# Will this change to a Trainium2 kernel pass its check?

The kernel runs 3 model parts in a row (vith, minicpm2, bitnet) on the 8 cores of one Trainium2 chip. It is written with Tile and Bass and kept as a source tree under src/, which a build step joins into one file. The check builds it, runs it in the instruction-level simulator with the race detector on, and compares the outputs with a reference. The source before the change passes.

## The change

~~~diff
--- a/src/common/stream.py
+++ b/src/common/stream.py
@@ -1,5 +1,5 @@
 from src.common.section import section
-RING = 4
+RING = 6
 class Load:
     def __init__(self, name, src, stage, view=lambda t: t[:], cut=1):
         self.name, self.src, self.stage, self.view, self.cut = name, src, stage, view, cut
@@ -36,11 +36,13 @@
         for _ in range(count):
             with section(self.k, f"load_{self.issued}"):
                 self._issue()
-    def beside(self, count):
+    def beside(self, count, each=1):
         k = self.k
-        for _ in range(count):
+        while count > 0:
             if k.pe.count:
                 k.nc.sync.wait_ge(k.pe.sem, k.pe.count)
-            self._issue()
+            for _ in range(min(each, count)):
+                self._issue()
+            count -= each
             yield
 
--- a/src/schedule.py
+++ b/src/schedule.py
@@ -26,26 +26,26 @@
     weave(k, "warm_start", warm(k, 3, 1, 8))
 def _vith(k, stream):
     k.stage = "v_qkv"
-    weave(k, "v_qkv0", v_qkv.run(k, V0), (stream.beside(6), 0, 1))
-    weave(k, "v_qkv1", v_qkv.run(k, V1), (stream.beside(6), 0, 1))
+    weave(k, "v_qkv0", v_qkv.run(k, V0), (stream.beside(8, 2), 0, 1))
+    weave(k, "v_qkv1", v_qkv.run(k, V1), (stream.beside(9, 2), 0, 1))
     weave(k, "m_tables", m_tables.turn(k))
     weave(k, "b_tables", b_tables.build(k))
     k.stage = "v_attn"
-    weave(k, "v_attn0", v_attention.run(k, V0), (stream.beside(6), 0, 1), (warm(k, 0, 6, 3), 0, 1))
+    weave(k, "v_attn0", v_attention.run(k, V0), (stream.beside(10, 2), 0, 1), (warm(k, 0, 6, 3), 0, 1))
     weave(k, "v_oproj0", v_oproj.run(k, V0))
     v_oproj.share(k, V0)
-    weave(k, "v_attn1", v_attention.run(k, V1), (stream.beside(2), 0, 1), (warm(k, 0, 6, 3), 0, 1))
+    weave(k, "v_attn1", v_attention.run(k, V1), (stream.beside(8, 2), 0, 1), (warm(k, 0, 6, 3), 0, 1))
     weave(k, "v_norm0", v_norms.second(k, V0), (v_oproj.run(k, V1, banks=(0, 1, 3, 4)), 0, 1))
     v_norms.share(k, V0)
     v_oproj.share(k, V1)
     weave(k, "b_keys", b_cache.turns(k, [(lo, min(60, lo + 8), 3 + i % 5, i % 2 == 0) for i, lo in enumerate(range(0, 60, 8))]), (m_mlp.clear(k), 4, 1))
     k.stage = "v_mlp"
-    weave(k, "v_up0", v_mlp.up(k, V0, banks=(0, 1, 3, 4, 5), lag=4), (v_norms.second(k, V1), 1, 1), (stream.beside(6), 0, 1))
+    weave(k, "v_up0", v_mlp.up(k, V0, banks=(0, 1, 3, 4, 5), lag=4), (v_norms.second(k, V1), 1, 1))
     v_norms.share(k, V1)
-    weave(k, "v_down0", v_mlp.down(k, V0), (stream.beside(3), 0, 1))
+    weave(k, "v_down0", v_mlp.down(k, V0))
     v_oproj.share(k, V0)
-    weave(k, "v_up1", v_mlp.up(k, V1), (stream.beside(4), 0, 1))
-    weave(k, "v_down1", v_mlp.down(k, V1, every=5), (_v0_to_m(k), 0, 1), (stream.beside(2), 0, 1))
+    weave(k, "v_up1", v_mlp.up(k, V1))
+    weave(k, "v_down1", v_mlp.down(k, V1, every=5), (_v0_to_m(k), 2, 1))
     m_norms.share(k, A)
     m_norms.share(k, B)
     v_oproj.share(k, V1)
@@ -59,26 +59,26 @@
 def _minicpm2(k, stream):
     k.stage = "m_ab"
     weave(k, "m_qkva", warm(k, 3, 1, 8), (m_qkv.run(k, A), 0, 1), (m_norms.keep_input(k, A), 0, 1))
-    weave(k, "m_attna", m_attention.run(k, A), (m_qkv.run(k, B), 0, 1), (stream.beside(5), 0, 1))
+    weave(k, "m_attna", m_attention.run(k, A), (m_qkv.run(k, B), 0, 1), (stream.beside(8, 2), 0, 1), (v_output.turn(k, V0, (2, 2)), 0, 1))
+    v_output.store(k, V0)
     weave(k, "m_oproja", m_oproj.run(k, A))
     m_oproj.share(k, A)
-    weave(k, "m_firstc", _v1_to_m(k), (stream.beside(2), 0, 1), (m_norms.keep_input(k, B), 3, 1))
+    weave(k, "m_firstc", _v1_to_m(k), (m_norms.keep_input(k, B), 3, 1))
     m_norms.share(k, C)
     weave(k, "m_attnb0", m_attention.run(k, B, (0,)), (warm(k, 0, 4, 2), 0, 1))
     weave(k, "m_norm2a", m_norms.second(k, A), (m_norms.keep_input(k, C), 2, 1))
     m_norms.share(k, A)
-    weave(k, "m_attnb1", m_attention.run(k, B, (1,)), (v_output.turn(k, V0, (1, 2)), 0, 1), (warm(k, 0, 4, 3), 0, 1))
-    v_output.store(k, V0)
-    weave(k, "m_gatea", m_mlp.gate_up(k, A, every=12, lag=1), (m_attention.run(k, B, (2,)), 0, 1), (stream.beside(6), 0, 1))
+    weave(k, "m_attnb1", m_attention.run(k, B, (1,)), (v_output.turn(k, V1, (1, 2)), 0, 1), (warm(k, 0, 4, 3), 0, 1))
+    v_output.store(k, V1)
+    weave(k, "m_gatea", m_mlp.gate_up(k, A, every=12, lag=1), (m_attention.run(k, B, (2,)), 0, 1), (stream.beside(5), 0, 1))
     weave(k, "m_downa", m_mlp.down(k, A))
     m_oproj.share(k, A)
     weave(k, "m_oprojb", m_oproj.run(k, B, banks=(0, 1, 3, 4)))
     m_oproj.share(k, B)
-    weave(k, "m_qkvc", m_qkv.run(k, C), (v_output.turn(k, V1, (6, 7)), 0, 1))
+    weave(k, "m_qkvc", m_qkv.run(k, C))
     k.stage = "m_c"
     weave(k, "b_first", _a_to_bitnet(k))
     b_norms.share(k)
-    v_output.store(k, V1)
     weave(k, "m_attnc0", m_attention.run(k, C, (0,)), (m_output.turn(k, A, (1, 2)), 0, 1), (warm(k, 0, 4, 3), 0, 1))
 def _a_to_bitnet(k):
     yield from m_output.finish(k, A)
@@ -110,19 +110,19 @@
     b_norms.share(k)
     m_oproj.share(k, B)
     weave(k, "m_gatec0", m_mlp.gate_up(k, C, 0, 2, every=12), (stream.beside(4), 0, 1))
-    weave(k, "b_gate", b_mlp.gate(k), (stream.beside(4), 0, 1))
-    weave(k, "b_up", b_mlp.up(k), (m_output.finish(k, B), 1, 1))
+    weave(k, "m_finb", m_output.finish(k, B))
+    weave(k, "b_gate", b_mlp.gate(k), (m_output.turn(k, B, (6, 7)), 1, 1), (stream.beside(4), 0, 1))
+    m_output.store(k, B)
+    weave(k, "b_up", b_mlp.up(k))
     b_mlp.share(k)
     v_output.to_dram(k)
-    m_output.to_dram(k, A)
+    m_output.to_dram(k, A, B)
     k.stage = "tail"
-    weave(k, "m_gatec1", m_mlp.gate_up(k, C, 2, 4, every=12), (m_output.turn(k, B, (6, 7)), 0, 1))
+    weave(k, "m_gatec1", m_mlp.gate_up(k, C, 2, 4, every=12))
     weave(k, "b_down", b_down.run(k))
     b_down.store(k)
     weave(k, "m_downc", m_mlp.down(k, C, banks=(0, 1, 3, 4)))
     m_oproj.share(k, C)
-    m_output.store(k, B)
-    m_output.to_dram(k, B)
     weave(k, "m_finc", m_output.finish(k, C))
     weave(k, "m_rowsc", m_output.turn(k, C, (6, 7)))
     m_output.store_last(k, C)
--- a/src/vith/plan.py
+++ b/src/vith/plan.py
@@ -38,7 +38,7 @@
         (f"v_part{_n}", (128, CORES, TILES * _w), BF16, "v_attn", "v_mlp" if _p is V0 else "m_ab"),
         (f"v_rs{_n}", (128, CORES, TILES * _w), BF16, "start", "v_mlp" if _p is V0 else "m_ab"),
         (f"v_hid{_n}", (128, HID_TILES, _p.count), BF16, "v_mlp", "v_mlp"),
-        (f"v_y{_n}", (128, TILES, _w), BF16, "v_mlp", "m_ab" if _p is V0 else "m_c"),
+        (f"v_y{_n}", (128, TILES, _w), BF16, "v_mlp", "m_ab"),
     ]
 def _rows(name, p=128):
     return lambda k: k.ins[name][:, :].rearrange("(t p) m -> p t m", p=p)
~~~

## Review

The diff raises RING from 4 to 6 in src/common/stream.py and lets beside issue two loads after one wait. From that hunk: what does RING size, and what does _issue wait on before it overwrites a ring slot?

~~~text
$ cat -n src/common/stream.py | sed -n '1,60p'
1	from src.common.section import section
2	RING = 4
3	class Load:
4	    def __init__(self, name, src, stage, view=lambda t: t[:], cut=1):
5	        self.name, self.src, self.stage, self.view, self.cut = name, src, stage, view, cut
6	    def pieces(self):
7	        return [(self, i) for i in range(self.cut)]
8	    def operands(self, k, i):
9	        dst, src = self.view(k.sb[self.name]), self.src(k)
10	        if self.cut == 1:
11	            return dst, src
12	        n = dst.shape[1]
13	        lo, hi = i * n // self.cut, (i + 1) * n // self.cut
14	        return dst[:, lo:hi], src[:, lo:hi]
15	class Stream:
16	    def __init__(self, k, loads, stages):
17	        self.k, self.stages = k, stages
18	        self.queue = [piece for load in loads for piece in load.pieces()]
19	        self.issued, self.counts = 0, {}
20	        self.ring = [k.tc.alloc_semaphore(f"load{i}") for i in range(RING)]
21	    def _issue(self):
22	        k, (load, i) = self.k, self.queue.pop(0)
23	        assert self.stages.index(load.stage) <= self.stages.index(k.stage), f"{load.name} is not due in {k.stage}"
24	        if self.counts.get("section") is not k.done:
25	            self.counts = {"section": k.done}
26	        slot = self.issued % RING
27	        sem, before = self.ring[slot], self.counts.get(slot, 0)
28	        if before:
29	            k.nc.sync.wait_ge(sem, before)
30	        dst, src = load.operands(k, i)
31	        k.nc.sync.dma_start(dst, src).then_inc(sem, 16)
32	        self.counts[slot] = before + 16
33	        k.done.setdefault((sem, before + 16), []).append(k.sb[load.name][:])
34	        self.issued += 1
35	    def now(self, count):
36	        for _ in range(count):
37	            with section(self.k, f"load_{self.issued}"):
38	                self._issue()
39	    def beside(self, count):
40	        k = self.k
41	        for _ in range(count):
42	            if k.pe.count:
43	                k.nc.sync.wait_ge(k.pe.sem, k.pe.count)
44	            self._issue()
45	            yield
~~~

The ring sizes semaphores, not bytes: lines 26-32 wait for the slot's earlier count within a section, and line 23 asserts that a load's stage is due. Lines 43-44 show a wait on k.pe before a load. From the schedule hunks: how do the stages, sections and loads follow each other in src/schedule.py?

~~~text
$ cat -n src/schedule.py | sed -n '1,80p'
1	from src.bitnet import cache as b_cache, down as b_down, mix as b_mix, mlp as b_mlp, norms as b_norms, oproj as b_oproj, qkv as b_qkv, rope as b_rope, scores as b_scores, tables as b_tables
2	from src.common import consts, vectors
3	from src.common.matmul import warm
4	from src.common.parts import A, B, C, V0, V1
5	from src.common.section import weave
6	from src.minicpm2 import attention as m_attention, mlp as m_mlp, norms as m_norms, oproj as m_oproj, output as m_output, qkv as m_qkv, tables as m_tables
7	from src.vith import attention as v_attention, embed, mlp as v_mlp, norms as v_norms, oproj as v_oproj, output as v_output, qkv as v_qkv
8	STAGES = ["start", "v_qkv", "v_attn", "v_mlp", "m_ab", "m_c", "b_attn", "b_oproj", "b_mlp", "tail", "end"]
9	def _start(k, stream):
10	    embed.load(k)
11	    embed.load_vectors(k)
12	    weave(k, "vectors_clear", vectors.clear(k))
13	    consts.build(k)
14	    stream.now(3)
15	    vectors.load(k)
16	    weave(k, "embed", embed.turn(k))
17	    for half in (V0, V1):
18	        weave(k, f"v_first{half.name}", v_norms.first(k, half))
19	        v_norms.share(k, half)
20	    m_tables.load(k, k.nc.sync)
21	    b_tables.load(k, k.nc.sync)
22	    m_tables.build(k)
23	    weave(k, "vectors", vectors.turn(k, 3))
24	    for half in (V0, V1):
25	        weave(k, f"v_bias{half.name}", v_norms.add_bias(k, half, "vith_b_o"))
26	    weave(k, "warm_start", warm(k, 3, 1, 8))
27	def _vith(k, stream):
28	    k.stage = "v_qkv"
29	    weave(k, "v_qkv0", v_qkv.run(k, V0), (stream.beside(6), 0, 1))
30	    weave(k, "v_qkv1", v_qkv.run(k, V1), (stream.beside(6), 0, 1))
31	    weave(k, "m_tables", m_tables.turn(k))
32	    weave(k, "b_tables", b_tables.build(k))
33	    k.stage = "v_attn"
34	    weave(k, "v_attn0", v_attention.run(k, V0), (stream.beside(6), 0, 1), (warm(k, 0, 6, 3), 0, 1))
35	    weave(k, "v_oproj0", v_oproj.run(k, V0))
36	    v_oproj.share(k, V0)
37	    weave(k, "v_attn1", v_attention.run(k, V1), (stream.beside(2), 0, 1), (warm(k, 0, 6, 3), 0, 1))
38	    weave(k, "v_norm0", v_norms.second(k, V0), (v_oproj.run(k, V1, banks=(0, 1, 3, 4)), 0, 1))
39	    v_norms.share(k, V0)
40	    v_oproj.share(k, V1)
41	    weave(k, "b_keys", b_cache.turns(k, [(lo, min(60, lo + 8), 3 + i % 5, i % 2 == 0) for i, lo in enumerate(range(0, 60, 8))]), (m_mlp.clear(k), 4, 1))
42	    k.stage = "v_mlp"
43	    weave(k, "v_up0", v_mlp.up(k, V0, banks=(0, 1, 3, 4, 5), lag=4), (v_norms.second(k, V1), 1, 1), (stream.beside(6), 0, 1))
44	    v_norms.share(k, V1)
45	    weave(k, "v_down0", v_mlp.down(k, V0), (stream.beside(3), 0, 1))
46	    v_oproj.share(k, V0)
47	    weave(k, "v_up1", v_mlp.up(k, V1), (stream.beside(4), 0, 1))
48	    weave(k, "v_down1", v_mlp.down(k, V1, every=5), (_v0_to_m(k), 0, 1), (stream.beside(2), 0, 1))
49	    m_norms.share(k, A)
50	    m_norms.share(k, B)
51	    v_oproj.share(k, V1)
52	def _v0_to_m(k):
53	    yield from v_output.finish(k, V0)
54	    for part in (A, B):
55	        yield from m_norms.first(k, part, k.dve.count)
56	def _v1_to_m(k):
57	    yield from v_output.finish(k, V1)
58	    yield from m_norms.first(k, C, k.dve.count)
59	def _minicpm2(k, stream):
60	    k.stage = "m_ab"
61	    weave(k, "m_qkva", warm(k, 3, 1, 8), (m_qkv.run(k, A), 0, 1), (m_norms.keep_input(k, A), 0, 1))
62	    weave(k, "m_attna", m_attention.run(k, A), (m_qkv.run(k, B), 0, 1), (stream.beside(5), 0, 1))
63	    weave(k, "m_oproja", m_oproj.run(k, A))
64	    m_oproj.share(k, A)
65	    weave(k, "m_firstc", _v1_to_m(k), (stream.beside(2), 0, 1), (m_norms.keep_input(k, B), 3, 1))
66	    m_norms.share(k, C)
67	    weave(k, "m_attnb0", m_attention.run(k, B, (0,)), (warm(k, 0, 4, 2), 0, 1))
68	    weave(k, "m_norm2a", m_norms.second(k, A), (m_norms.keep_input(k, C), 2, 1))
69	    m_norms.share(k, A)
70	    weave(k, "m_attnb1", m_attention.run(k, B, (1,)), (v_output.turn(k, V0, (1, 2)), 0, 1), (warm(k, 0, 4, 3), 0, 1))
71	    v_output.store(k, V0)
72	    weave(k, "m_gatea", m_mlp.gate_up(k, A, every=12, lag=1), (m_attention.run(k, B, (2,)), 0, 1), (stream.beside(6), 0, 1))
73	    weave(k, "m_downa", m_mlp.down(k, A))
74	    m_oproj.share(k, A)
75	    weave(k, "m_oprojb", m_oproj.run(k, B, banks=(0, 1, 3, 4)))
76	    m_oproj.share(k, B)
77	    weave(k, "m_qkvc", m_qkv.run(k, C), (v_output.turn(k, V1, (6, 7)), 0, 1))
78	    k.stage = "m_c"
79	    weave(k, "b_first", _a_to_bitnet(k))
80	    b_norms.share(k)
~~~

Lines 42-48 show fifteen loads issued under stage v_mlp that the change moves ahead of k.stage = "v_mlp" (line 42), and lines 70-77 show where v_output.turn runs today for V0 and V1, and where V0's rows are stored (line 71). The diff moves turn for V0 into m_attna with banks (2, 2). What do turn, finish and store in src/vith/output.py touch?

~~~text
$ cat -n src/vith/output.py | sed -n '1,60p'
1	from src.common import exchange, norm, residual, rows
2	from src.common.parts import A, B, C, V0
3	from src.vith.config import WIDTH
4	def _rows(k, part):
5	    return k.sb[f"rows{part.name}"][:, 0:WIDTH]
6	def finish(k, part):
7	    n = part.name
8	    yield from residual.add(k, k.sb[f"v_x{n}"][:], k.sb[f"v_rs{n}"][:], norm.BANK, copy16=k.sb[f"v_y{n}"][:], keep=False)
9	def turn(k, part, banks):
10	    yield from rows.turn(k, _rows(k, part), k.sb[f"v_y{part.name}"][:], banks)
11	def store(k, part):
12	    exchange.rows_everywhere(k, k.dram["v_out"][:, :], _rows(k, part), (A, B) if part is V0 else (C,))
13	def to_dram(k):
14	    k.nc.sync.dma_start(k.outs[0][:, :], k.dram["v_out"][:, :], cond=k.is_rank0)
~~~

In src/vith/output.py, line 10 hands the banks pair and the tiles rows and v_y to rows.turn, and line 12 stores the rows through exchange.rows_everywhere. The import on line 1 points to src/common/rows.py. With both banks equal to 2, what orders a second turn's write of the bank after the copy out of it?

~~~text
$ cat -n src/common/rows.py | sed -n '1,40p'
1	from src.common.section import wait
2	def turn(k, out, y, banks):
3	    nc, tiles, n = k.nc, y.shape[1], y.shape[2]
4	    for i, (b, lo) in enumerate(zip(banks, range(0, tiles, 8))):
5	        w = min(8, tiles - lo)
6	        ps = k.bank16(b, n, w * 128)
7	        for t in range(w):
8	            tr = nc.tensor.transpose(ps[:, t * 128 : (t + 1) * 128], y[:, lo + t, :], k.sb["ident"][:])
9	        v = k.pe.mark(tr)
10	        name, line, engine, copy = ("act", k.act, nc.scalar, nc.scalar.copy) if i % 2 == 0 else ("dve", k.dve, nc.vector, nc.vector.tensor_copy)
11	        wait(engine, k.pe, v)
12	        line.mark(copy(out[:, lo * 128 : (lo + w) * 128], ps))
13	        k.finish(pe=["ident", b, *k.named(y)], **{name: [b, *k.named(out)]})
14	        yield
~~~

In rows.turn the transposes of line 8 carry no wait for the copy of line 12, so banks (2, 2) give a hazard on bank 2 if V0 has more than 8 tiles. The import on line 1 points to src/common/section.py. Do section and weave there order two uses of one bank inside a section, and what do the weave numbers mean?

~~~text
$ cat -n src/common/section.py | sed -n '1,70p'
1	from contextlib import contextmanager
2	SETS = 3
3	class Line:
4	    def __init__(self, tc, name):
5	        self.sem, self.count = tc.alloc_semaphore(name), 0
6	    def mark(self, inst):
7	        inst.then_inc(self.sem, 1)
8	        self.count += 1
9	        return self.count
10	def wait(engine, line, count):
11	    if count:
12	        engine.wait_ge(line.sem, count)
13	class Lines:
14	    def __init__(self, tc):
15	        self.sets = [{n: Line(tc, f"{n}{i}") for n in ("pe", "act", "dve", "pool")} for i in range(SETS)]
16	        self.turn = 0
17	    def next(self):
18	        self.turn += 1
19	        lines = self.sets[self.turn % SETS]
20	        for line in lines.values():
21	            line.count = 0
22	        return lines
23	@contextmanager
24	def section(k, name):
25	    lines = k.lines.next()
26	    k.pe, k.act, k.dve, k.pool = (lines[n] for n in ("pe", "act", "dve", "pool"))
27	    k.done = {}
28	    with k.tc.tile_critical(name=name, done=k.done):
29	        yield
30	        for line in lines.values():
31	            if line.count:
32	                k.done.setdefault((line.sem, line.count), [])
33	def weave(k, name, main, *others):
34	    with section(k, name):
35	        for i, _ in enumerate(main):
36	            for stage, first, every in others:
37	                if i >= first and (i - first) % every == 0:
38	                    next(stage, None)
39	        for stage, _, _ in others:
40	            for _ in stage:
41	                pass
~~~

Section.py shows a section as one tile_critical (lines 24-32), and weave steps each companion after a main step from its first number on (lines 35-38). So turn's two steps follow m_attention steps 0 and 1. From the m_attna hunk: which banks does m_attention.run use, and does the tensor engine wait there on act?

~~~text
$ cat -n src/minicpm2/attention.py | sed -n '1,75p'
1	from src.common import attention
2	from src.common.section import wait
3	from src.minicpm2.config import DIM, HEADS, PART_TILES, TILE_SIZES, TILE_STARTS
4	def _operands(sb, j):
5	    if j == 0:
6	        return sb["m_q01"][0:64, :], sb["m_kq"][0:64, :]
7	    return (sb["m_q01"] if j == 1 else sb["m_kq"])[64:128, :], sb["m_k2"][64:128, :]
8	def _score(k, j, at, rows):
9	    sb, pe, end = k.sb, k.nc.tensor, at + rows
10	    q, key = _operands(sb, j)
11	    def go(ps):
12	        pe.matmul(ps, lhsT=q[:, at:end], rhs=key[:, 0:end], start=True, stop=False)
13	        return pe.matmul(ps[:, at:end], lhsT=sb["ident"][0:rows, 0:rows], rhs=sb["causal"][0:rows, 0:rows], start=False, stop=True)
14	    return go
15	def _mix(k, part, j):
16	    sb, nc, n = k.sb, k.nc, part.name
17	    row = 64 if j == 1 else 0
18	    def go(bank):
19	        ps = k.bank(bank, DIM, part.count, row0=row)
20	        last = PART_TILES[n][-1]
21	        for c in range(last + 1):
22	            rows, lo = TILE_SIZES[c], max(0, TILE_STARTS[c] - part.first)
23	            mm = nc.tensor.matmul(ps[:, lo:], lhsT=sb["m_v"][0:rows, c, :], rhs=sb[f"m_pt{n}"][0:rows, j, c, lo:], start=c == 0, stop=c == last)
24	        wait(nc.vector, k.pe, k.pe.mark(mm))
25	        return k.dve, k.dve.mark(nc.vector.tensor_copy(sb[f"m_mix{2 if j == 2 else '01'}{n}"][row : row + DIM, :], ps))
26	    return go
27	def run(k, part, heads=range(HEADS)):
28	    sb, n = k.sb, part.name
29	    units, mixes = [], {}
30	    for j in heads:
31	        for i in PART_TILES[n]:
32	            at, rows = TILE_STARTS[i], TILE_SIZES[i]
33	            store = sb[f"m_pt{n}"][:, j, 0 : i + 1, at - part.first : at - part.first + rows]
34	            units.append(attention.Unit(rows, at + rows, _score(k, j, at, rows), TILE_STARTS[0 : i + 1], store))
35	        mixes[len(units) - 1] = _mix(k, part, j)
36	    if 2 in heads:
37	        k.dve.mark(k.nc.vector.memset(sb[f"m_mix2{n}"][64:128, :], 0.0))
38	    yield from attention.run(k, units, sb["m_p"], sb["m_stat"], mixes, by_act=lambda u: u % 2 == 0)
39	    banks, names = attention.banks(units), [f"m_pt{n}", "m_p", "m_stat"]
40	    k.finish(
41	        pe=[*banks, *names, *(["m_q01"] if set(heads) - {2} else []), *(["m_kq"] if set(heads) - {1} else []), *(["m_k2"] if set(heads) - {0} else []), "m_v", "ident", "causal"],
42	        act=[*banks, *names],
43	        dve=[*banks, *names, *[f"m_mix{m}{n}" for m in ("01", "2") if set(heads) & ({0, 1} if m == "01" else {2})]],
44	    )
45	    yield
~~~

In minicpm2/attention.py line 38 defers the order of banks and waits to src/common/attention.py, and lines 40-44 release its banks at the end. Reading on there: which banks do the units hold, which wait does the tensor engine make on act or dve at step 0 and 1, and may bank 2 be in use?

~~~text
$ cat -n src/common/attention.py | sed -n '1,75p'
1	from src.common.hw import ALU, FN, X
2	from src.common.section import wait
3	S_BANKS, T_BANKS = (3, 4, 5), (6, 7)
4	RING = 3
5	def banks(units):
6	    return (*S_BANKS[: len(units)], *T_BANKS[: len(units)])
7	class Unit:
8	    def __init__(self, rows, keys, score, starts, store):
9	        self.rows, self.keys, self.score, self.starts, self.store = rows, keys, score, starts, store
10	def run(k, units, p_ring, stat, mixes, by_act):
11	    pe, dve, act = k.nc.tensor, k.nc.vector, k.nc.scalar
12	    n = len(units)
13	    scored, peaked, exped, normed, turned, stored = ({} for _ in range(6))
14	    free = {}
15	    ident = k.sb["ident"]
16	    def score(u):
17	        unit = units[u]
18	        if u - 3 in exped:
19	            wait(pe, k.act, exped[u - 3])
20	        scored[u] = k.pe.mark(unit.score(k.bank(S_BANKS[u % 3], unit.rows, unit.keys)))
21	    def peak(u):
22	        unit, st = units[u], stat[0 : units[u].rows, u, :]
23	        ps = k.bank(S_BANKS[u % 3], unit.rows, unit.keys)
24	        wait(dve, k.pe, scored[u])
25	        peaked[u] = k.dve.mark(dve.reduce_max(st[:, 0:1], ps, axis=X, negate=True))
26	        wait(act, k.dve, peaked[u])
27	        if u - RING in turned:
28	            wait(act, k.pe, turned[u - RING])
29	        p = p_ring[0 : unit.rows, u % RING, 0 : unit.keys]
30	        exped[u] = k.act.mark(act.activation(p, ps, FN.Exp, bias=st[:, 0:1], accum_out=st[:, 1:2]))
31	    def turn(u):
32	        unit, st = units[u], stat[0 : units[u].rows, u, :]
33	        p = p_ring[0 : unit.rows, u % RING, :]
34	        wait(dve, k.act, exped[u])
35	        wait(dve, k.dve, k.dve.mark(dve.reciprocal(st[:, 2:3], st[:, 1:2])))
36	        normed[u] = k.dve.mark(dve.tensor_scalar(p[:, 0 : unit.keys], p[:, 0 : unit.keys], st[:, 2:3], None, op0=ALU.mult))
37	        if u % 2 in free:
38	            wait(pe, *free[u % 2])
39	        wait(pe, k.dve, normed[u])
40	        ps = k.bank16(T_BANKS[u % 2], 128, len(unit.starts) * unit.rows)
41	        for c, at in enumerate(unit.starts):
42	            tr = pe.transpose(ps[:, c * unit.rows : (c + 1) * unit.rows], p[:, at : at + 128], ident[0 : unit.rows, 0 : unit.rows])
43	        turned[u] = k.pe.mark(tr)
44	    def store(u):
45	        unit = units[u]
46	        src = k.bank16(T_BANKS[u % 2], 128, len(unit.starts) * unit.rows).rearrange("p (c n) -> p c n", n=unit.rows)
47	        line, engine, copy = (k.act, act, act.copy) if by_act(u) else (k.dve, dve, dve.tensor_copy)
48	        wait(engine, k.pe, turned[u])
49	        stored[u] = free[u % 2] = (line, line.mark(copy(unit.store, src)))
50	    def mix(u):
51	        for v in range(max(0, u - 1), u + 1):
52	            wait(pe, *stored[v])
53	        free[u % 2] = mixes[u](T_BANKS[u % 2])
54	    score(0)
55	    for step in range(n + 2):
56	        if step + 1 < n:
57	            score(step + 1)
58	        if step < n:
59	            peak(step)
60	        yield
61	        if 0 <= step - 1 < n:
62	            turn(step - 1)
63	        if 0 <= step - 2 < n:
64	            store(step - 2)
65	            if step - 2 in mixes:
66	                mix(step - 2)
~~~

Common/attention.py uses banks 3 to 5 and 6 and 7 (line 3), and score(2) makes no act wait (lines 18-19), since a wait starts at unit 3. So bank 2 in rows.turn stays unguarded there by attention. From rows.turn's range(0, tiles, 8): how many tiles has v_y, and which stages do the loads carry?

~~~text
$ grep -rnE '(WIDTH|^TILES|HID_TILES)[A-Z_, ]* = |"rows|rows\{|v_y|BANK[S]? = |Load\(|banks=\(|^(QKV|CORES)' src
src/minicpm2/config.py:2:WIDTH = 1536
src/minicpm2/config.py:3:TILES = WIDTH // 128
src/minicpm2/config.py:9:HID_TILES = 4
src/minicpm2/output.py:4:    return k.sb[{"a": "m_rowsa", "b": "rows0", "c": "rows1"}[part.name]][0 : part.width, :]
src/minicpm2/mlp.py:6:BANKS = (0, 1)
src/minicpm2/plan.py:34:    ("rows0", (32, WIDTH), BF16, "m_ab", "end"),
src/minicpm2/plan.py:35:    ("rows1", (32, WIDTH), BF16, "m_ab", "end"),
src/minicpm2/plan.py:63:    Load("m_wqkv", _tiles("minicpm2_w_q", cols=slice(0, 128)), "v_qkv", _part(0, 128)),
src/minicpm2/plan.py:64:    Load("m_wqkv", _tiles("minicpm2_w_k"), "v_qkv", _part(128, 192)),
src/minicpm2/plan.py:65:    Load("m_wqkv", _tiles("minicpm2_w_q", cols=slice(128, 192)), "v_qkv", _part(192, 256)),
src/minicpm2/plan.py:66:    Load("m_wqkv", _tiles("minicpm2_w_v"), "v_qkv", _part(256, 320)),
src/minicpm2/plan.py:67:    Load("m_wo01", lambda k: k.ins["minicpm2_w_o"][0:128, :], "v_attn"),
src/minicpm2/plan.py:68:    Load("m_wo2", lambda k: k.ins["minicpm2_w_o"][128:192, :], "v_attn", lambda t: t[0:64, :]),
src/minicpm2/plan.py:69:    Load("m_wgate", _tiles("minicpm2_w_gate"), "v_attn", cut=4),
src/minicpm2/plan.py:70:    Load("m_wup", _tiles("minicpm2_w_up"), "v_attn", cut=4),
src/minicpm2/plan.py:71:    Load("m_wdown", lambda k: k.ins["minicpm2_w_down"][0:384, :].rearrange("(t p) m -> p t m", p=128), "v_attn", lambda t: t[:, 0:3, :], cut=3),
src/minicpm2/plan.py:72:    Load("m_wdown", lambda k: k.ins["minicpm2_w_down"][384:480, :], "v_attn", lambda t: t[32:128, 3, :]),
src/minicpm2/norms.py:7:    return k.sb[f"v_y{half.name}"][:, :, slots]
src/minicpm2/oproj.py:3:BANKS = (0, 1)
src/schedule.py:38:    weave(k, "v_norm0", v_norms.second(k, V0), (v_oproj.run(k, V1, banks=(0, 1, 3, 4)), 0, 1))
src/schedule.py:43:    weave(k, "v_up0", v_mlp.up(k, V0, banks=(0, 1, 3, 4, 5), lag=4), (v_norms.second(k, V1), 1, 1), (stream.beside(6), 0, 1))
src/schedule.py:75:    weave(k, "m_oprojb", m_oproj.run(k, B, banks=(0, 1, 3, 4)))
src/schedule.py:100:    weave(k, "m_oprojc", m_oproj.run(k, C, banks=(0, 1, 3, 4)), (stream.beside(4), 0, 1))
src/schedule.py:107:    weave(k, "m_downb", m_mlp.down(k, B, banks=(0, 1, 3, 4)), (stream.beside(2), 0, 1))
src/schedule.py:122:    weave(k, "m_downc", m_mlp.down(k, C, banks=(0, 1, 3, 4)))
src/common/norm.py:3:BANK, STAT_BANK = 2, 7
src/common/attention.py:3:S_BANKS, T_BANKS = (3, 4, 5), (6, 7)
src/common/hw.py:7:CORES = 8
src/vith/config.py:2:WIDTH = 1280
src/vith/config.py:3:TILES = WIDTH // 128
src/vith/config.py:8:HID_TILES = HIDDEN // 128
src/vith/output.py:5:    return k.sb[f"rows{part.name}"][:, 0:WIDTH]
src/vith/output.py:8:    yield from residual.add(k, k.sb[f"v_x{n}"][:], k.sb[f"v_rs{n}"][:], norm.BANK, copy16=k.sb[f"v_y{n}"][:], keep=False)
src/vith/output.py:10:    yield from rows.turn(k, _rows(k, part), k.sb[f"v_y{part.name}"][:], banks)
src/vith/mlp.py:7:BANKS = (0, 1)
src/vith/plan.py:41:        (f"v_y{_n}", (128, TILES, _w), BF16, "v_mlp", "m_ab" if _p is V0 else "m_c"),
src/vith/plan.py:48:    Load("v_wv", _perm("vith_w_v"), "start"),
src/vith/plan.py:49:    Load("v_wq", _perm("vith_w_q"), "start"),
src/vith/plan.py:50:    Load("v_wk", _perm("vith_w_k"), "start"),
src/vith/plan.py:51:    Load("v_wo", _rows("vith_w_o", DIM), "start"),
(63 lines in all)
~~~

In src/vith/config.py WIDTH 1280 over 128 gives TILES 10, so rows.turn makes two groups, of 8 and of 2 tiles, and with (2, 2) both sit in bank 2. From the m_attna hunk, m_qkv.run(k, B) is stepped between them. In src/minicpm2/qkv.py, does it use bank 2 or make the tensor engine wait on act?

~~~text
$ cat -n src/minicpm2/qkv.py | sed -n '1,60p'
1	from src.common.hw import ALU
2	from src.common.section import wait
3	from src.minicpm2.config import DIM, PART_TILES, TILES, TILE_SIZES, TILE_STARTS
4	OUT = ("m_q01", "m_kq")
5	def _product(k, part, bank, rows, lo):
6	    h = k.sb[f"m_hall{part.name}"][:].rearrange("p r (t n) -> p r t n", n=part.width)
7	    ps = k.bank(bank, rows, part.count)
8	    for t in range(TILES):
9	        mm = k.nc.tensor.matmul(ps, lhsT=k.sb["m_wqkv"][:, t, lo : lo + rows], rhs=h[:, :, t, :], start=t == 0, stop=t == TILES - 1)
10	    return ps, k.pe.mark(mm)
11	def _first_term(k, part, i, ps, v):
12	    nc, sb, n = k.nc, k.sb, part.count
13	    wait(nc.scalar, k.pe, v)
14	    raw = k.act.mark(nc.scalar.copy(sb["m_raw"][:, i, 0:n], ps))
15	    wait(nc.vector, k.act, raw)
16	    t1 = k.dve.mark(nc.vector.scalar_tensor_tensor(sb["m_t1"][:, i, 0:n], ps, sb["m_scale"][:, i : i + 1], sb["m_cos"][:, part.cols], op0=ALU.mult, op1=ALU.mult))
17	    return raw, t1
18	def _cross_term(k, part, i, bank, raw):
19	    nc, sb, n = k.nc, k.sb, part.count
20	    ps = k.bank(bank, 128, n)
21	    wait(nc.tensor, k.act, raw)
22	    v = k.pe.mark(nc.tensor.matmul(ps, lhsT=sb["m_turn"][:], rhs=sb["m_raw"][:, i, 0:n], start=True, stop=True))
23	    wait(nc.vector, k.pe, v)
24	    v = k.dve.mark(nc.vector.scalar_tensor_tensor(sb["m_t2"][:, i, 0:n], ps, sb["m_scale"][:, i : i + 1], sb["m_sin"][:, part.cols], op0=ALU.mult, op1=ALU.mult))
25	    wait(nc.vector, k.dve, v)
26	    return k.dve.mark(nc.vector.tensor_tensor(sb[OUT[i]][:, part.cols], sb["m_t1"][:, i, 0:n], sb["m_t2"][:, i, 0:n], op=ALU.add))
27	def _turn_values(k, part, bank, copied):
28	    nc, sb = k.nc, k.sb
29	    tiles = PART_TILES[part.name]
30	    rows = TILE_SIZES[tiles[0]]
31	    ps = k.bank16(bank, rows, len(tiles) * DIM)
32	    wait(nc.tensor, k.act, copied)
33	    for i, c in enumerate(tiles):
34	        tr = nc.tensor.transpose(ps[:, i * DIM : (i + 1) * DIM], sb["m_vt"][:, TILE_STARTS[c] : TILE_STARTS[c] + rows], sb["ident"][0:DIM, 0:DIM])
35	    wait(nc.vector, k.pe, k.pe.mark(tr))
36	    k.dve.mark(nc.vector.tensor_copy(sb["m_v"][0:rows, tiles[0] : tiles[-1] + 1, :], ps.rearrange("p (c d) -> p c d", d=DIM)))
37	def run(k, part):
38	    nc, sb = k.nc, k.sb
39	    ps1, v = _product(k, part, 0, 128, 128)
40	    raw1, cos1 = _first_term(k, part, 1, ps1, v)
41	    yield
42	    ps0, v = _product(k, part, 1, 128, 0)
43	    raw0, cos0 = _first_term(k, part, 0, ps0, v)
44	    yield
45	    wait(nc.tensor, k.dve, cos1)
46	    turned1 = _cross_term(k, part, 1, 0, raw1)
47	    wait(nc.tensor, k.dve, cos0)
48	    psv, v = _product(k, part, 1, DIM, 256)
49	    wait(nc.scalar, k.pe, v)
50	    copied = k.act.mark(nc.scalar.copy(sb["m_vt"][:, part.cols], psv))
51	    yield
52	    wait(nc.tensor, k.dve, turned1)
53	    turned0 = _cross_term(k, part, 0, 0, raw0)
54	    wait(nc.tensor, k.act, copied)
55	    ps = k.bank(1, 128, part.count)
56	    v = k.pe.mark(nc.tensor.matmul(ps, lhsT=sb["swap"][0:64, :], rhs=sb["m_kq"][0:64, part.cols], start=True, stop=True))
57	    wait(nc.scalar, k.pe, v)
58	    k.act.mark(nc.scalar.copy(sb["m_k2"][64:128, part.cols], ps[64:128, :]))
59	    yield
60	    wait(nc.tensor, k.dve, turned0)
~~~

In minicpm2/qkv.py, steps 0 and 1 use banks 0 and 1 and hold no tensor-engine wait; the first, line 45, belongs to step 2. So turn's second transposes meet no wait there. From beside and the moved loads: which stages do the remaining loads carry, in what order do they queue, and where is bank16 defined?

~~~text
$ grep -rnE 'Load\(("[vb]|f"|n|_)|def bank|def finish|Stream\(|LOADS|cut=|alloc_psum|psum' src
src/main.py:20:        run(k, Stream(k, vith.LOADS + bitnet.KEYS + minicpm2.LOADS + bitnet.LOADS, STAGES))
src/minicpm2/output.py:5:def finish(k, part):
src/minicpm2/plan.py:62:LOADS = [
src/minicpm2/plan.py:69:    Load("m_wgate", _tiles("minicpm2_w_gate"), "v_attn", cut=4),
src/minicpm2/plan.py:70:    Load("m_wup", _tiles("minicpm2_w_up"), "v_attn", cut=4),
src/minicpm2/plan.py:71:    Load("m_wdown", lambda k: k.ins["minicpm2_w_down"][0:384, :].rearrange("(t p) m -> p t m", p=128), "v_attn", lambda t: t[:, 0:3, :], cut=3),
src/common/arena.py:43:        self.banks = [nc.alloc_psum_tensor(f"bank{i}", [128, 512], F32) for i in range(8)]
src/common/stream.py:4:    def __init__(self, name, src, stage, view=lambda t: t[:], cut=1):
src/common/attention.py:5:def banks(units):
src/common/kernel.py:9:    def bank(self, i, rows, cols, row0=0, col0=0):
src/common/kernel.py:11:    def bank16(self, i, rows, cols, row0=0, col0=0):
src/common/kernel.py:14:    def finish(self, **used):
src/vith/output.py:6:def finish(k, part):
src/vith/plan.py:47:LOADS = [
src/vith/plan.py:48:    Load("v_wv", _perm("vith_w_v"), "start"),
src/vith/plan.py:49:    Load("v_wq", _perm("vith_w_q"), "start"),
src/vith/plan.py:50:    Load("v_wk", _perm("vith_w_k"), "start"),
src/vith/plan.py:51:    Load("v_wo", _rows("vith_w_o", DIM), "start"),
src/vith/plan.py:52:    Load("v_wup", _rows("vith_w_up"), "start", cut=5),
src/vith/plan.py:53:    Load("v_wdown", _rows("vith_w_down"), "start", cut=5),
src/bitnet/plan.py:56:KEYS = [Load("b_kraw", _pairs("bitnet_k_past"), "v_qkv", cut=6)]
src/bitnet/plan.py:57:LOADS = [
src/bitnet/plan.py:58:    Load("b_wqkv", _tiles("bitnet_w_q"), "m_ab", _part(0, Q_COLS), cut=5),
src/bitnet/plan.py:59:    Load("b_wqkv", _tiles("bitnet_w_k"), "m_ab", _part(Q_COLS, KV_END)),
src/bitnet/plan.py:60:    Load("b_wqkv", _tiles("bitnet_w_v"), "m_ab", _part(KV_END, QKV)),
src/bitnet/plan.py:61:    Load("b_v", _pairs("bitnet_v_past"), "m_ab", cut=6),
src/bitnet/plan.py:62:    Load("b_wo", _tiles("bitnet_w_o"), "b_attn", cut=5),
src/bitnet/plan.py:63:    Load("b_wgate", _tiles("bitnet_w_gate"), "b_oproj", cut=5),
src/bitnet/plan.py:64:    Load("b_wup", _tiles("bitnet_w_up"), "b_oproj", cut=5),
src/bitnet/plan.py:65:    Load("b_wdown", _tiles("bitnet_w_down", HID), "b_mlp", cut=8),
~~~

The lists give 14 + 6 + 18 = 38 pieces before the bitnet loads, equal to 3 + 8 + 9 + 10 + 8; the first 20 are due by v_qkv and the next 18 by v_attn, so line 23's assertion holds there. The grep placed bank16 and finish in src/common/kernel.py, lines 9-14. Does either add a wait?

~~~text
$ cat -n src/common/kernel.py | sed -n '1,45p'
1	from src.common.hw import BF16
2	from src.common.section import Lines
3	class Kernel:
4	    def __init__(self, tc, ins, outs, arena):
5	        self.tc, self.nc, self.ins, self.outs = tc, tc.nc, ins, outs
6	        self.sb, self.banks = arena, arena.banks
7	        self.lines = Lines(tc)
8	        self.dram = {}
9	    def bank(self, i, rows, cols, row0=0, col0=0):
10	        return self.banks[i][row0 : row0 + rows, col0 : col0 + cols]
11	    def bank16(self, i, rows, cols, row0=0, col0=0):
12	        view = self.banks[i][row0 : row0 + rows, :].bitcast(BF16)
13	        return view[:, col0 : col0 + cols]
14	    def finish(self, **used):
15	        for name, things in used.items():
16	            line = getattr(self, name)
17	            assert line.count, name
18	            listed = self.done.setdefault((line.sem, line.count), [])
19	            listed.extend((self.banks[t] if isinstance(t, int) else self.sb[t])[:] for t in things)
20	    def named(self, *aps):
21	        return [self.sb.name_of[ap.tensor.name] for ap in aps]
~~~

In kernel.py, lines 9-13 slice a fixed PSUM bank and lines 14-19 only list tiles and banks in k.done under a semaphore count, so neither adds a wait inside m_attna. One hazard left is the plan hunk, which ends v_y of V1 in m_ab. In src/common/arena.py, where do stages decide placement, and what orders the next owner of those bytes?

~~~text
$ cat -n src/common/arena.py | sed -n '1,60p'
1	from concourse import mybir
2	from src.common.hw import BF16, F32
3	ALIGN = 64
4	SPARE = 1024
5	def bytes_of(shape, dtype):
6	    n = mybir.dt.size(dtype)
7	    for d in shape[1:]:
8	        n *= d
9	    return -(-n // ALIGN) * ALIGN
10	def lay(entries, stages, base, limit):
11	    spans = {}
12	    for order, (name, shape, dtype, first, last) in enumerate(entries):
13	        a, b = stages.index(first), stages.index(last)
14	        assert a <= b and name not in spans, name
15	        spans[name] = (bytes_of(shape, dtype), a, b, order)
16	    queue = sorted(spans, key=lambda n: (-(spans[n][2] - spans[n][1]) * spans[n][0], spans[n][3]))
17	    for _ in range(50):
18	        placed, out = [], {}
19	        for name in queue:
20	            size, a, b, _ = spans[name]
21	            at = base
22	            for lo, hi in sorted((lo, hi) for lo, hi, c, d in placed if not (d < a or b < c)):
23	                if lo - at >= size:
24	                    break
25	                at = max(at, hi)
26	            if at + size > limit:
27	                break
28	            placed.append((at, at + size, a, b))
29	            out[name] = at
30	        else:
31	            return out, max(hi for _, hi, _, _ in placed)
32	        queue.remove(name)
33	        queue.insert(max(0, len(out) // 2), name)
34	    raise AssertionError(f"{name}: no room for {size} bytes")
35	class Arena:
36	    def __init__(self, nc, entries, stages):
37	        base = -(-nc.sbuf_base // ALIGN) * ALIGN
38	        at, top = lay(entries, stages, base, nc.sbuf_usable_end - SPARE)
39	        print(f"SBUF plan: {top - base} bytes from {base} of {nc.sbuf_usable_end}")
40	        self.slab = nc.alloc_sbuf_tensor("arena", [128, (top - nc.sbuf_base) // 2], BF16)
41	        self.sb = {e[0]: nc.alloc_sbuf_tensor_at(e[0], list(e[1]), e[2], offset=at[e[0]]) for e in entries}
42	        self.name_of = {t.name: n for n, t in self.sb.items()}
43	        self.banks = [nc.alloc_psum_tensor(f"bank{i}", [128, 512], F32) for i in range(8)]
44	    def __getitem__(self, name):
45	        return self.sb[name]
~~~

In arena.py, lines 18-26 share bytes between tiles with disjoint stages and line 34 raises when no room is left; those lines do not show what orders a next owner. The repacking, the moved m_output stores and exchange therefore stay open. Does the check report a race on bank 2 in m_attna?

## Verdict

1. The change moves V0's v_output.turn into m_attna with banks (2, 2), brings loads forward, widens the semaphore ring, ends V1's v_y in m_ab, and moves output stores.
2. Loads: stream.py:23 asserts stages. The plans give 24 pieces due by v_qkv and 14 more by v_attn; 3+8+9 = 20 are issued by the end of v_qkv and the next 10+8 = 18 in v_attn. Lines 26-32 still wait per slot. These close the stage hazard.
3. Bank 2: vith/config.py:2-3 gives 10 tiles, so rows.py:4-5 makes groups of 8 and 2. The first fills columns 0-1023, the second 0-255, of the same bank (kernel.py:11-13). The ACT copy at rows.py:10-12 reads the first; the transposes at line 8 do not wait for it. Formerly (1, 2) kept the groups apart.
4. Now only another tensor-engine wait could order them. weave (section.py:35-38) puts the groups after steps 0 and 1. Between them stand score(2), without a wait since u-3 is negative (attention.py:18-19), and qkv.py:42-44, without a tensor-engine wait; the first is line 45, in step 2. Stream waits are on sync (stream.py:43-44). finish (kernel.py:14-19) adds no wait inside the section.
5. Thus PE overwrites bank 2 while ACT may still read it: a data race.
6. Open: arena repacking after the plan hunk (arena.py:18-34), output stores and the later bank moves. They were not closed, and weigh less than step 4.

Forecast: data race.

## The check

~~~text
tile_stack_vith_minicpm2_bitnet.py: 50 modules, 1680 lines
E   concourse.bass_interp.WorkerRaceCondition: Worker process crashed during simulation: 2 (exit code 1), 3 (exit code 1), 6 (exit code 1), 7 (exit code 1), 8 (exit code 1)
E   Worker 2 raised bass_rust.PsumBankConflict: PSUM bank conflict (core 1): PE WRITE(bank2) and the earlier Activation READ(bank2) both use PSUM bank 2, partitions 0-31, and nothing orders them: the earlier instruction is Activation instruction #75 and engine PE is only synchronized with Activation instructions through #72. Two engines may not access one 2048-byte PSUM bank within the same 32-partition quadrant at the same time, reads included and whether or not their bytes overlap (here partitions 0-31 on Activation and 0-31 on PE): the bank is one single-ported RAM per partition and the hardware does not arbitrate. On trn2 the NEFF runs to completion and NRT reports TRAINIUM_NC_ERROR_TYPE_PSUM_COLLISION (NRT_EXEC_COMPLETED_WITH_ERR, code 1004), a colliding read can return corrupted data and a colliding Activation or DVE write is mostly dropped; measured for every pairing of a PE write, an Activation read or write and a DVE read or write in one block, clean across quadrants and across banks. Order the two with a semaphore wait, or put them on different banks. (neuron-cc's scheduler
E   Prior Instruction I-1794 : ACT TensorCopy wait:S[pe2]>=28 out=[dt.bfloat16@timed_kernel/rows0_181_set:[[1536, 32], [1, 1024]]] in=[dt.bfloat16@bank2_set:[[1024, 32], [1, 1024]]]  update:S[act2]++1 layer=timed_kernel
E   Current Instruction I-1820 :  PE Matmult out=[dt.bfloat16@bank2_set:[[1024, 32], [1, 128]]] in=[dt.bfloat16@timed_kernel/ident_94_set:[[128, 128], [1, 128]], dt.bfloat16@timed_kernel/v_y0_147_set+256:[[320, 128], [1, 32]]] start_tensor_calc=True stop_tensor_calc=True is_transpose=True tile_size=(128, 32) tile_position=(0, 0)  layer=timed_kernel
E   Prior READ AP: PhysicalAccessPattern(ap=[[1024, 32], [1, 1024]], offset=0, dtype=dt.bfloat16, dynamic_ap_info=None, memref='bank2', memsetref='bank2_set', shape_register=None, bass_ap=None)
E   Current WRITE AP: PhysicalAccessPattern(ap=[[1024, 32], [1, 128]], offset=0, dtype=dt.bfloat16, dynamic_ap_info=None, memref='bank2', memsetref='bank2_set', shape_register=None, bass_ap=None)
E   Prior Instruction Traceback:
E     File "test_sim_stack_vith_minicpm2_bitnet.py", line 1161, in test_tile_stack_vith_minicpm2_bitnet
E       _rtest()
E     File "test_sim_stack_vith_minicpm2_bitnet.py", line 867, in test_tile_stack_vith_minicpm2_bitnet
E       _ret = tile_stack_vith_minicpm2_bitnet_kernel(tc, ins, outs)
E     File "src/main.py:20, in tile_stack_vith_minicpm2_bitnet_kernel
E       schedule__run(k, common_stream__Stream(k, vith_plan__LOADS + bitnet_plan__KEYS + minicpm2_plan__LOADS + bitnet_plan__LOADS, schedule__STAGES))
E     File "src/schedule.py:133, in schedule__run
E       schedule___minicpm2(k, stream)
E     File "src/schedule.py:62, in schedule___minicpm2
E       common_section__weave(k, "m_attna", minicpm2_attention__run(k, common_parts__A), (minicpm2_qkv__run(k, common_parts__B), 0, 1), (stream.beside(8, 2), 0, 1), (vith_output__turn(k, common_parts__V0, (2, 2)), 0, 1))
E     File "src/common/section.py:38, in common_section__weave
E       next(stage, None)
E     File "src/vith/output.py:10, in vith_output__turn
E       yield from common_rows__turn(k, vith_output___rows(k, part), k.sb[f"v_y{part.name}"][:], banks)
E     File "src/common/rows.py:12, in common_rows__turn
E       line.mark(copy(out[:, lo * 128 : (lo + w) * 128], ps))
E   Current Instruction Traceback:
E     File "test_sim_stack_vith_minicpm2_bitnet.py", line 1161, in test_tile_stack_vith_minicpm2_bitnet
E       _rtest()
E     File "test_sim_stack_vith_minicpm2_bitnet.py", line 867, in test_tile_stack_vith_minicpm2_bitnet
E       _ret = tile_stack_vith_minicpm2_bitnet_kernel(tc, ins, outs)
E     File "src/main.py:20, in tile_stack_vith_minicpm2_bitnet_kernel
E       schedule__run(k, common_stream__Stream(k, vith_plan__LOADS + bitnet_plan__KEYS + minicpm2_plan__LOADS + bitnet_plan__LOADS, schedule__STAGES))
E     File "src/schedule.py:133, in schedule__run
E       schedule___minicpm2(k, stream)
E     File "src/schedule.py:62, in schedule___minicpm2
E       common_section__weave(k, "m_attna", minicpm2_attention__run(k, common_parts__A), (minicpm2_qkv__run(k, common_parts__B), 0, 1), (stream.beside(8, 2), 0, 1), (vith_output__turn(k, common_parts__V0, (2, 2)), 0, 1))
E     File "src/common/section.py:38, in common_section__weave
E       next(stage, None)
E     File "src/vith/output.py:10, in vith_output__turn
E       yield from common_rows__turn(k, vith_output___rows(k, part), k.sb[f"v_y{part.name}"][:], banks)
E     File "src/common/rows.py:8, in common_rows__turn
E       tr = nc.tensor.transpose(ps[:, t * 128 : (t + 1) * 128], y[:, lo + t, :], k.sb["ident"][:])
E   (The other workers' errors are in this exception's `raised`, and on stderr.)
1 failed
~~~

## Finding the cause

The check reports PsumBankConflict on bank 2 in m_attna: the transpose of rows.py:8 against the ACT copy of rows.py:12, as the trace said. Banks 0 and 1 belong to m_qkv and 3 to 7 to attention there, so bank 2 stays. Does a tensor-engine wait for the earlier copy from the same bank cure it?

The message names a PE write of bank 2 after an unordered Activation read of bank 2, traced to src/schedule.py:62 with turn for V0 and banks (2, 2), and to src/common/rows.py:12 and 8. V0 has 10 tiles, so rows.turn makes two groups. The first group's transposes fill bank 2 and ACT copies them out at line 12 as its instruction #75. After the next weave step the second group's transposes write bank 2 again, while PE is synchronized with Activation only through #72. Neither score(2) (attention.py:18-20) nor the second step of m_qkv (qkv.py:42-44) makes PE wait. The moved turn with (2, 2) in the m_attna hunk set it off; (1, 2) gave each group its own bank.

~~~diff
--- a/src/common/rows.py
+++ b/src/common/rows.py
@@ -1,15 +1,18 @@
 from src.common.section import wait
 def turn(k, out, y, banks):
     nc, tiles, n = k.nc, y.shape[1], y.shape[2]
+    copied = {}
     for i, (b, lo) in enumerate(zip(banks, range(0, tiles, 8))):
         w = min(8, tiles - lo)
         ps = k.bank16(b, n, w * 128)
+        if b in copied:
+            wait(nc.tensor, *copied[b])
         for t in range(w):
             tr = nc.tensor.transpose(ps[:, t * 128 : (t + 1) * 128], y[:, lo + t, :], k.sb["ident"][:])
         v = k.pe.mark(tr)
         name, line, engine, copy = ("act", k.act, nc.scalar, nc.scalar.copy) if i % 2 == 0 else ("dve", k.dve, nc.vector, nc.vector.tensor_copy)
         wait(engine, k.pe, v)
-        line.mark(copy(out[:, lo * 128 : (lo + w) * 128], ps))
+        copied[b] = (line, line.mark(copy(out[:, lo * 128 : (lo + w) * 128], ps)))
         k.finish(pe=["ident", b, *k.named(y)], **{name: [b, *k.named(out)]})
         yield
 
~~~

The bank 2 conflict in m_attna should be gone, since PE waits for the count of the first ACT copy, which is queued ahead and needs no later PE work. The kernel likely passes; the arena repacking and the moved m_output stores have not been examined.

~~~text
tile_stack_vith_minicpm2_bitnet.py: 50 modules, 1683 lines
Relative error of output 0 in the simulator: 3.357e-03
Relative error of output 1 in the simulator: 3.805e-03
Relative error of output 2 in the simulator: 6.495e-03
1 passed
~~~

The fix was run again with one part left out at a time (lines of the changed kernel):
- src/common/rows.py:4: needed; without it: E   NameError: name 'copied' is not defined
- src/common/rows.py:7: needed; without it: E   concourse.bass_interp.WorkerRaceCondition: Worker process crashed during simulation: 1 (exit code 1), 2 (exit code 1), 3 (exit code 1), 4 (exit code 1), 5 (exit code 1), 6 (exit code 1), 7 (exit c
- src/common/rows.py:12: needed; without it: E   concourse.bass_interp.WorkerRaceCondition: Worker process crashed during simulation: 1 (exit code 1), 2 (exit code 1), 3 (exit code 1), 4 (exit code 1), 5 (exit code 1), 7 (exit code 1), 8 (exit c

## Why

In src/common/rows.py, rows.turn splits V0's 10 tiles of v_y0 into groups of 8 and 2. The change moved this turn into the section m_attna with banks (2, 2). The second group's PE transposes (line 8) then wrote bank 2 with no wait for the ACT copy (line 12) that reads the first group from it into rows0. The check raised PsumBankConflict: the copy was Activation instruction #75, and PE was synchronized only through #72. With a PE wait for that copy's count added, the kernel passed; with the added wait left out, the run ended in a WorkerRaceCondition, its printed line cut off before any bank.

In these runs, the two groups of V0's turn held on separate banks, or on one bank with a PE wait for the earlier copy, and failed on one bank without it.

Read before the verdict: src/common/stream.py:1-60, src/schedule.py:1-80, src/vith/output.py:1-60, src/common/rows.py:1-40, src/common/section.py:1-70, src/minicpm2/attention.py:1-75, src/common/attention.py:1-75, src/minicpm2/qkv.py:1-60, src/common/kernel.py:1-45, src/common/arena.py:1-60.
